# Will this change to a Trainium2 kernel pass its check?

The kernel runs 3 model parts in a row (w2v, aftf, olmo1) on the 8 cores of one Trainium2 chip. It is written with Tile and Bass and kept as a source tree under src/, which a build step joins into one file. The check builds it, runs it in the instruction-level simulator with the race detector on, and compares the outputs with a reference. The source before the change passes.

## The change

~~~diff
--- a/src/aftf/mlp.py
+++ b/src/aftf/mlp.py
@@ -10,10 +10,11 @@
     def up(self, i):
         nc, ps = self.env.nc, self.ups()
         for k in range(KT):
-            nc.tensor.matmul(ps[:], self.weights.up.view[:, k, i * P : (i + 1) * P], self.h[:, :, k, :], start=k == 0, stop=k == KT - 1)
+            last = nc.tensor.matmul(ps[:], self.weights.up.view[:, k, i * P : (i + 1) * P], self.h[:, :, k, :], start=k == 0, stop=k == KT - 1)
         nc.scalar.activation(self.hid[:, i, :], ps[:], ACT.Gelu_apprx_tanh, bias=self.b_up[:, i : i + 1])
         if i == HID_TILES - 1:
             self.weights.up.done()
+        return last
     def down(self, m):
         nc, ps = self.env.nc, self.downs()
         for i in range(HID_TILES):
--- a/src/common/stream.py
+++ b/src/common/stream.py
@@ -1,5 +1,7 @@
+from concourse import mybir
 from src.common.arena import SLOTS
 from src.common.base import BF16, P
+WAIT = mybir.DependencyInfo(mybir.DependencyClass.Sync, mybir.DependencyReason.DATA)
 SLOT = 4096
 class Block:
     def __init__(self, stream, srcs):
@@ -11,14 +13,17 @@
         return one
     def done(self):
         self.stream.release(self)
-def fetch(env, sem, tile, transfers, queue=None):
+def fetch(env, sem, tile, transfers, queue=None, behind=None):
     with env.tc.tile_critical(name="fetch", done={(sem, 16 * len(transfers)): [tile]}):
+        if behind is not None:
+            env.tc.add_manual_dep(env.tc.active_crit_inst, behind.ins.name, WAIT, reason="gate of the stream")
         for dst, src in transfers:
             (queue or env.nc.sync).dma_start(dst, src).then_inc(sem, 16)
 class Stream:
     def __init__(self, env, slots):
         self.env, self.slots, self.blocks, self.loaded, self.freed = env, slots, [], 0, 0
         self.sems = [env.tc.alloc_semaphore(f"slot{i}") for i in range(SLOTS)]
+        self.gate, self.paused = None, False
     def plan(self, loads):
         new = [Block(self, src if isinstance(src, list) else [src]) for src in loads]
         self.blocks += new
@@ -31,12 +36,22 @@
                 _, k, n = src.shape
                 block.views.append(slot[:, at : at + k * n].rearrange("p (k n) -> p k n", k=k))
                 at += k * n
-            fetch(self.env, self.sems[self.loaded % SLOTS], slot, list(zip(block.views, block.srcs)))
+            fetch(self.env, self.sems[self.loaded % SLOTS], slot, list(zip(block.views, block.srcs)), behind=self.gate)
             self.loaded += 1
     def release(self, block):
         block.over = True
         while self.freed < len(self.blocks) and self.blocks[self.freed].over:
             self.freed += 1
+        if not self.paused:
+            self.fill(self.freed + SLOTS)
+    def pause(self):
+        self.paused = True
+    def more(self, count, gate):
+        self.gate = gate
+        assert self.loaded + count <= self.freed + SLOTS
+        self.fill(self.loaded + count)
+    def resume(self, gate):
+        self.paused, self.gate = False, gate
         self.fill(self.freed + SLOTS)
 def row_tiles(w):
     return w[:, :].rearrange("(k p) n -> p k n", p=P)
--- a/src/olmo1/glu.py
+++ b/src/olmo1/glu.py
@@ -10,7 +10,7 @@
         for side in range(2):
             ps, w = banks[side](), blocks[i // 2 * 2 + side].view
             for k in range(KT2):
-                nc.tensor.matmul(ps[:], w[:, k, c], h[:, k, :], start=k == 0, stop=k == KT2 - 1)
+                last = nc.tensor.matmul(ps[:], w[:, k, c], h[:, k, :], start=k == 0, stop=k == KT2 - 1)
             sides.append(ps)
         silu = silus()
         nc.scalar.activation(silu[:], sides[0][:], ACT.Silu)
@@ -18,7 +18,7 @@
         if i % 2:
             blocks[i - 1].done()
             blocks[i].done()
-        between.get(i, lambda: None)()
+        between.get(i, lambda last: None)(last)
     return out
 def down_product(env, blocks, hid, part, t):
     nc = env.nc
--- a/src/schedule.py
+++ b/src/schedule.py
@@ -58,11 +58,11 @@
         env.cols.load(env, env.hold, 7, "rest", aftf_config.VECTORS + olmo1_config.VECTORS, env.nc.gpsimd)
         held["near"] = Near(env, side)
         held["rows"] = own.load_rows(env, side)
-    attend(env, more_loads, lambda: held["near"].exponentials(), w2v, lands.mix)
+    attend(env, more_loads, w2v, lands.mix)
     env.cols.turn(env, "w2v")
     env.cols.turn(env, "rest")
     near = held["near"]
-    near.turn()
+    near.exponentials()
     tail = arena.space("work")
     z = tail.tile([P, KT, OWN], F32, "w2v_z")
     h2 = tail.tile([P, KT, OWN], BF16, "w2v_h2")
@@ -83,6 +83,7 @@
     mlp(range(0, FULL), every, wide_hids, (0, 1, 2), True).run()
     own.add_bias(env, z)
     mlp(range(FULL, 8), NEXT, hids[NEXT.stop], (0, 1, 2), False).run()
+    env.stream.pause()
     rest = mlp(range(FULL, 8), REST, hids[REST.stop], (0, 1), True)
     output.add_up(env, acc, z, y, NEXT)
     x, a = y[:, :, NEXT], tail.over()
@@ -93,7 +94,9 @@
     norm.mean()
     norm.variance(load, then=tables.GELU)
     aftf_own.gather_norm(env, norm, h, lands.h1)
-    rest.step(10)
+    rest.step(4)
+    near.turn()
+    rest.step(6)
     f = Features(env, a.over(), aftf, lands.h1, near.turned)
     f.keys()
     f.values()
@@ -114,7 +117,8 @@
     flat = "p k t -> p (k t)"
     env.links.gather([(lands.h2[:].rearrange("p r k t -> p r (k t)"), o.h[:].rearrange(flat))], "R p f -> S p R f")
     m = SharedMlp(env, o.space.over(), aftf, lands.h2, env.cols["aftf_b_mup"])
-    for i in range(aftf_config.HID_TILES):
+    env.stream.more(5, m.up(0))
+    for i in range(1, aftf_config.HID_TILES):
         m.up(i)
     for i in range(KT):
         m.down(i)
@@ -133,7 +137,7 @@
     def load_residual():
         held["res"] = finish.residual(env, space, lands.y1)
         env.nc.sync.dma_start(env.outs[1][:, :], lands.y1)
-    hid = glu.hidden(env, space, olmo1.glu, h, {0: send_y1, 1: send_y0, 4: load_residual})
+    hid = glu.hidden(env, space, olmo1.glu, h, {0: lambda _: send_y1(), 1: lambda _: send_y0(), 2: env.stream.resume, 4: lambda _: load_residual()})
     env.links.store(held["sent"], [(env.outs[0][:, :], lands.y0)])
     return space, hid, held["res"]
 def last_part(env, weights, lands, state):
--- a/src/w2v/attend.py
+++ b/src/w2v/attend.py
@@ -1,12 +1,13 @@
 from src.common import tables
 from src.common.base import BF16, CORES, P
+from src.common.warm import warm
 from src.w2v.config import OWN
 from src.w2v.entry import Entry
 from src.w2v.maxima import Maxima
 from src.w2v.mixing import Mixing
 from src.w2v.qkv import Heads, Projection
 PROJECT = [
-    *(("T", 2), ("Q", 0, 0), ("K", 0, 0), ("V", 0, 0), ("T", 3), ("T", 4), ("T", 5), ("Q", 0, 1), ("K", 0, 1), ("V", 0, 1)),
+    *(("Q", 0, 0), ("K", 0, 0), ("V", 0, 0), ("T", 2), ("T", 3), ("T", 4), ("T", 5), ("Q", 0, 1), ("K", 0, 1), ("V", 0, 1)),
     *(("T", 6), ("M", 2), ("T", 7), ("M", 2), ("Q", 1, 0), ("M", 2), ("K", 1, 0), ("M", 2), ("V", 1, 0), ("M", 1), ("T", 8), ("M", 1)),
     *(("R", 0, 0), ("T", 9), ("M", 2), ("M", 2), ("Q", 1, 1), ("M", 2), ("K", 1, 1), ("M", 2), ("M", 2), ("V", 1, 1)),
 ]
@@ -20,10 +21,11 @@
     *(("E", 1, 0, 3), ("E", 1, 0, 4), ("E", 1, 1, 0), ("S", 1, 0), ("E", 1, 1, 1), ("F", 1, 0), ("S", 1, 1), ("E", 1, 1, 2), ("F", 1, 1)),
     *(("E", 1, 1, 3), ("E", 1, 1, 4), ("S", 1, 2), ("S", 1, 3), ("F", 1, 2), ("S", 1, 4), ("F", 1, 3), ("F", 1, 4)),
 ]
-def attend(env, more_loads, between, weights, own):
+def attend(env, more_loads, weights, own):
     tables.switch(env, tables.LOGEXP)
     work, ring = env.arena.space("work"), env.arena.space("ring", skip=env.arena.base_of_slot(8))
     entry = Entry(env, ring)
+    warm(env, 7, 4.5)
     entry.load(0, 2)
     env.stream.fill(1)
     entry.load(2, 5)
@@ -63,7 +65,6 @@
     for name in MIX_FIRST:
         step(name)
     mixing.more_banks()
-    between()
     for name in MIX_SECOND:
         step(name)
     env.links.scatter([(own[:], mix[:])], "R p S a -> S p R a")
~~~

## Review

The diff moves near.exponentials and near.turn in src/schedule.py and adds pause, more and resume around the weight stream. In which order do near.exponentials and near.turn now stand against tail, norm, Features and the MLP steps in src/schedule.py?

~~~text
$ cat -n src/schedule.py | sed -n '36,115p'
36	        env.stream = Stream(env, env.arena.space("ring").turns(SLOTS, [P, SLOT], BF16, "slot"))
37	        plan = env.stream.plan
38	        weights = (
39	            w2v_loads.Weights(plan(w2v_loads.loads(ins))),
40	            aftf_loads.Weights(plan(aftf_loads.loads(ins))),
41	            olmo1_loads.Weights(plan(olmo1_loads.loads(ins))),
42	        )
43	        lands = FirstLands(env)
44	        with session(env, lands, 3):
45	            state = first_part(env, weights, lands)
46	        lands = SecondLands(env)
47	        with session(env, lands, 5):
48	            state = second_part(env, weights, lands, state)
49	        lands = LastLands(env)
50	        with session(env, lands, 4):
51	            last_part(env, weights[2], lands, state)
52	def first_part(env, weights, lands):
53	    arena, (w2v, aftf, _) = env.arena, weights
54	    side = arena.space("lands", skip=12 * 1024)
55	    held = {}
56	    def more_loads():
57	        env.cols.load(env, env.hold, 6, "w2v", w2v_config.VECTORS, env.nc.gpsimd)
58	        env.cols.load(env, env.hold, 7, "rest", aftf_config.VECTORS + olmo1_config.VECTORS, env.nc.gpsimd)
59	        held["near"] = Near(env, side)
60	        held["rows"] = own.load_rows(env, side)
61	    attend(env, more_loads, lambda: held["near"].exponentials(), w2v, lands.mix)
62	    env.cols.turn(env, "w2v")
63	    env.cols.turn(env, "rest")
64	    near = held["near"]
65	    near.turn()
66	    tail = arena.space("work")
67	    z = tail.tile([P, KT, OWN], F32, "w2v_z")
68	    h2 = tail.tile([P, KT, OWN], BF16, "w2v_h2")
69	    y = env.hold.tile([P, KT, OWN], BF16, "y0")
70	    every = slice(0, OWN)
71	    hids = {c.stop: tail.turns(4, [P, c.stop - c.start], BF16, f"w2v_hid{c.start}_{c.stop}") for c in (NEXT, REST)}
72	    scratch = tail.over()
73	    zb = scratch.tile([P, KT, OWN], BF16, "w2v_zb")
74	    res = own.residual(env, scratch, *held["rows"])
75	    warm(env, 4, 1.5)
76	    own.out_project(env, w2v.w_o, lands.mix, res, z, zb)
77	    wide_hids = scratch.turns(4, [P, OWN], BF16, "w2v_hid")
78	    own.norm(env, scratch, z, zb, h2)
79	    acc = Accumulators(env, (5, 6, 7), OWN, "w2v_acc")
80	    def mlp(js, cols, hid, banks, release):
81	        ups = arena.banks(banks, [P, cols.stop - cols.start], F32, "w2v_up_ps")
82	        return Pass(env, w2v.mlp, h2[:, :, cols], env.cols["w2v_b_up"], acc, ups, hid, js, cols, release)
83	    mlp(range(0, FULL), every, wide_hids, (0, 1, 2), True).run()
84	    own.add_bias(env, z)
85	    mlp(range(FULL, 8), NEXT, hids[NEXT.stop], (0, 1, 2), False).run()
86	    rest = mlp(range(FULL, 8), REST, hids[REST.stop], (0, 1), True)
87	    output.add_up(env, acc, z, y, NEXT)
88	    x, a = y[:, :, NEXT], tail.over()
89	    load = tables.switch(env, tables.LOGEXP)
90	    norm = aftf_own.first_norm(env, a, x)
91	    h = a.tile([P, KT, 64], BF16, "aftf_h")
92	    mix = a.tile([P, aftf_config.TOKENS], BF16, "aftf_mix")
93	    norm.mean()
94	    norm.variance(load, then=tables.GELU)
95	    aftf_own.gather_norm(env, norm, h, lands.h1)
96	    rest.step(10)
97	    f = Features(env, a.over(), aftf, lands.h1, near.turned)
98	    f.keys()
99	    f.values()
100	    f.gates()
101	    rest.step(2)
102	    f.turns()
103	    rest.step(2)
104	    f.mix(mix[:])
105	    env.links.scatter([(lands.mix1[:], mix[:])], "R p (S a) -> S p R a")
106	    rest.run()
107	    output.add_up(env, acc, z, y, REST)
108	    o = aftf_own.Own(env, a.over(), x, aftf.w_o, lands.mix1)
109	    o.project()
110	    return o, y
111	def second_part(env, weights, lands, state):
112	    (_, aftf, olmo1), (o, y) = weights, state
113	    o.second_norm()
114	    flat = "p k t -> p (k t)"
115	    env.links.gather([(lands.h2[:].rearrange("p r k t -> p r (k t)"), o.h[:].rearrange(flat))], "R p f -> S p R f")
~~~

The new near.exponentials stands before tail = arena.space("work"), line 66, and near.turn falls inside rest.step(10), line 96, while acc holds banks 5, 6 and 7 and the ups of rest use banks 0 and 1. Which banks, bytes and engines does Near, reached from its name at line 59, use?

~~~text
$ cat -n src/aftf/near.py | sed -n '1,60p'
1	from src.common.base import ACT, ALU, AX, BF16, F32, P
2	from src.common.stream import fetch
3	from src.aftf.config import TILES, TOKENS
4	class Near:
5	    def __init__(self, env, space):
6	        self.env = env
7	        self.pos = space.tile([P, TILES, TOKENS], BF16, "pos")
8	        self.rows = space.tile([P, TILES, TOKENS], BF16, "near_rows")
9	        self.top = space.tile([P, TILES], F32, "pos_top")
10	        self.turned = env.hold.tile([P, TILES, TOKENS], BF16, "near_t")
11	        src = env.ins["aftf_pos"][:, :].rearrange("(t p) r -> p t r", p=P)
12	        fetch(env, env.tc.alloc_semaphore("pos"), self.pos, [(self.pos[:], src)], env.nc.gpsimd)
13	    def exponentials(self):
14	        nc, near = self.env.nc, self.rows
15	        nc.vector.tensor_reduce(self.top[:], self.pos[:], axis=AX.X, op=ALU.max, negate=True)
16	        for t in range(TILES):
17	            nc.scalar.activation(near[:, t, :], self.pos[:, t, :], ACT.Exp, bias=self.top[:, t : t + 1])
18	        pattern = [[P, TILES], [-1, TOKENS]]
19	        nc.gpsimd.affine_select(near[:], near[:], pattern=pattern, compare_op=ALU.is_ge, fill=0.0, base=0, channel_multiplier=1)
20	    def turn(self):
21	        for r in range(TILES):
22	            ps = self.env.arena.bank(4 + r % 2, [P, TILES, P], BF16, "near_turn")
23	            for t in range(r, TILES):
24	                self.env.nc.tensor.transpose(ps[:, t, :], self.rows[:, t, r * P : (r + 1) * P], self.env.consts.identity[:])
25	            self.env.nc.vector.tensor_copy(self.turned[:, r, r * P :], ps[:, r:, :].rearrange("p t c -> p (t c)"))
~~~

src/aftf/near.py line 22 takes banks 4 and 5 for near_turn, and lines 13 to 19 run exponentials on the vector, scalar and gpsimd engines. Bank 5 is also named for acc at src/schedule.py line 79, used by rest. Where are bank, banks and Accumulators defined, and which other calls take banks?

~~~text
$ grep -rnE '\.banks?\(|def banks?\(|class Accumulators|Accumulators\(|def (bank|space|over|turns|tile|step|add_up)\b|\.release\(' src
src/olmo1/finish.py:14:    ps = env.arena.bank(4 + t, [P, OUT], F32, "share_ps")
src/olmo1/glu.py:7:    banks = [arena.banks((2 * side, 2 * side + 1), [P, TOKENS], F32, f"glu_ps{side}") for side in range(2)]
src/olmo1/glu.py:26:        ps = env.arena.bank(4 * (1 - t % 2) + c, [P, BANK], F32, "down_ps")
src/schedule.py:79:    acc = Accumulators(env, (5, 6, 7), OWN, "w2v_acc")
src/schedule.py:81:        ups = arena.banks(banks, [P, cols.stop - cols.start], F32, "w2v_up_ps")
src/common/norm.py:30:        self.stat = lambda what: env.arena.bank(bank, [P, self.n], F32, f"{name}_{what}")
src/common/warm.py:5:    ps = env.arena.bank(bank, [P, BANK], F32, "warm_ps")
src/common/arena.py:22:    def space(self, zone, skip=0, size=None):
src/common/arena.py:26:    def bank(self, number, shape, dtype, name):
src/common/arena.py:29:    def banks(self, numbers, shape, dtype, name):
src/common/arena.py:30:        return Turns(lambda i: self.bank(numbers[i % len(numbers)], shape, dtype, name))
src/common/arena.py:45:    def tile(self, shape, dtype, name):
src/common/arena.py:47:    def turns(self, n, shape, dtype, name):
src/common/arena.py:50:    def over(self):
src/common/stream.py:13:        self.stream.release(self)
src/common/mlp.py:21:    def step(self, count=1):
src/common/project.py:2:class Accumulators:
src/common/project.py:6:        self.held = [env.arena.bank(b, [P, self.per, n], F32, f"{name}{i}") for i, b in enumerate(numbers)]
src/common/rows.py:4:    ps = env.arena.bank(bank, [tokens, KT, P], BF16, f"{name}_ps")
src/common/rows.py:11:    ps = env.arena.bank(bank, [P, KT, tokens], BF16, f"{name}_ps")
src/common/columns.py:21:        ps = env.arena.bank(bank, [P, total], BF16, f"turn_{group}")
src/aftf/near.py:22:            ps = self.env.arena.bank(4 + r % 2, [P, TILES, P], BF16, "near_turn")
src/aftf/mlp.py:8:        self.ups = env.arena.banks((2, 3), [P, TOKENS], F32, "aftf_up_ps")
src/aftf/mlp.py:9:        self.downs = env.arena.banks((4, 2, 3), [P, TOKENS], F32, "aftf_down_ps")
src/aftf/mlp.py:29:    def add_up(self, land, z, y):
src/aftf/mlp.py:30:        nc, ps = self.env.nc, self.env.arena.bank(4, [P, KT, OWN], F32, "aftf_sum_ps")
src/aftf/own.py:23:        acc = Accumulators(self.env, (3,), OWN, "aftf_o_ps")
src/aftf/features.py:12:        ps = self.env.arena.bank(bank, [P, TOKENS], F32, f"aftf_proj{j}")
src/aftf/features.py:33:        ps = self.env.arena.bank(bank, [P, TILES, P], BF16, f"{name}_turn")
src/aftf/features.py:37:    def turns(self):
src/aftf/features.py:42:        acc = self.env.arena.bank(bank, [P, TOKENS], F32, f"{name}_ps")
src/w2v/mixing.py:9:        self.ps = env.arena.banks((0, 2), [P, HEADS, BANK], F32, "exp_ps")
src/w2v/mixing.py:10:        self.sum = env.arena.banks((4,), [P, HEADS, E + 1], F32, "mix_ps")
src/w2v/mixing.py:11:        self.turn_ps = env.arena.banks((5,), [P, P], BF16, "mix_turn")
src/w2v/mixing.py:21:        self.sum = self.env.arena.banks((4, 6), [P, HEADS, E + 1], F32, "mix_ps")
src/w2v/mixing.py:22:        self.turn_ps = self.env.arena.banks((5, 7), [P, P], BF16, "mix_turn")
src/w2v/output.py:4:def add_up(env, acc, z, y, cols):
src/w2v/maxima.py:8:        self.ps = env.arena.banks((6, 7), [P, HALF], F32, "max_ps")
src/w2v/maxima.py:12:    def step(self, count):
src/w2v/maxima.py:23:        ps = self.env.arena.bank(5, [P, last - first, P], BF16, "max_turn")
(47 lines in all)
~~~

The grep puts bank at src/common/arena.py lines 26 to 30, and Accumulators at src/common/project.py lines 2 to 6 opens its banks once in the constructor and keeps them in held. How is a bank tile allocated, and how do space, tile, over and the base_of_slot arithmetic place bytes?

~~~text
$ cat -n src/common/arena.py | sed -n '1,60p'
1	from math import prod
2	from concourse import mybir
3	from src.common.base import KIB
4	SLOT_BYTES = 8 * KIB
5	SLOTS = 16
6	ZONES = dict(hold=11 * KIB, lands=24 * KIB + 512, work=44 * KIB, ring=SLOTS * SLOT_BYTES)
7	LIMIT = 207 * KIB + 768
8	ALIGN = 32
9	BANK_BYTES = 2 * KIB
10	class Arena:
11	    def __init__(self, stack, tc):
12	        assert sum(ZONES.values()) <= LIMIT, sum(ZONES.values())
13	        self.sbuf = stack.enter_context(tc.sbuf_pool(name="arena", bufs=1))
14	        self.psum = stack.enter_context(tc.psum_pool(name="banks", bufs=1))
15	        self.base, at = {}, 0
16	        for name, size in ZONES.items():
17	            self.base[name] = at
18	            at += size
19	    @staticmethod
20	    def base_of_slot(n):
21	        return n * SLOT_BYTES
22	    def space(self, zone, skip=0, size=None):
23	        end = self.base[zone] + (ZONES[zone] if size is None else skip + size)
24	        assert end <= self.base[zone] + ZONES[zone]
25	        return Space(self, zone, self.base[zone] + skip, end)
26	    def bank(self, number, shape, dtype, name):
27	        assert number * BANK_BYTES + prod(shape[1:]) * mybir.dt.size(dtype) <= 8 * BANK_BYTES
28	        return self.psum.tile(shape, dtype, name=name, offset=number * BANK_BYTES)
29	    def banks(self, numbers, shape, dtype, name):
30	        return Turns(lambda i: self.bank(numbers[i % len(numbers)], shape, dtype, name))
31	class Turns:
32	    def __init__(self, make):
33	        self.make, self.count = make, 0
34	    def __call__(self):
35	        self.count += 1
36	        return self.make(self.count - 1)
37	class Space:
38	    def __init__(self, arena, zone, at, end):
39	        self.arena, self.zone, self.at, self.end = arena, zone, at, end
40	    def _take(self, shape, dtype):
41	        at, size = self.at, prod(shape[1:]) * mybir.dt.size(dtype)
42	        self.at += -(-size // ALIGN) * ALIGN
43	        assert self.at <= self.end, f"{self.zone}: {self.at - self.end} bytes too many"
44	        return at
45	    def tile(self, shape, dtype, name):
46	        return self.arena.sbuf.tile(shape, dtype, name=name, offset=self._take(shape, dtype))
47	    def turns(self, n, shape, dtype, name):
48	        places = [self._take(shape, dtype) for _ in range(n)]
49	        return Turns(lambda i: self.arena.sbuf.tile(shape, dtype, name=name, offset=places[i % n]))
50	    def over(self):
51	        return Space(self.arena, self.zone, self.at, self.end)
~~~

The grep puts Accumulators at src/common/project.py lines 2 to 6, built at src/schedule.py line 79 with banks 5, 6 and 7 before near.turn in the new order. When are its matmuls started and stopped, and until when do the tiles in held stay in use?

~~~text
$ cat -n src/common/project.py | sed -n '1,40p'
1	from src.common.base import BANK, F32, KT, P
2	class Accumulators:
3	    def __init__(self, env, numbers, n, name):
4	        self.n, self.per = n, BANK // n
5	        assert len(numbers) * self.per >= KT
6	        self.held = [env.arena.bank(b, [P, self.per, n], F32, f"{name}{i}") for i, b in enumerate(numbers)]
7	    def __getitem__(self, m):
8	        return self.held[m // self.per][:, m % self.per, :]
9	    def opens_bank(self, m):
10	        return m % self.per == 0
11	    def drain(self, fn):
12	        for i, bank in enumerate(self.held):
13	            m = slice(i * self.per, min((i + 1) * self.per, KT))
14	            if m.start < KT:
15	                fn(bank[:, : m.stop - m.start, :], m)
16	def project(env, acc, weights, act):
17	    for m in range(KT):
18	        for k in range(KT):
19	            env.nc.tensor.matmul(acc[m], weights(k)[:, m * P : (m + 1) * P], act(k), start=k == 0, stop=k == KT - 1)
~~~

src/common/arena.py line 28 puts a bank tile at an explicit offset of one PSUM pool, and src/common/project.py line 6 holds bank 5 until drain, so near_turn with r odd would lie on a live acc tile. What does the library do with a tile placed over a live older tile: wait for its release, or release it by itself?

~~~text
$ grep -rnE 'overlap.*(tile|offset|release)|release.*(overlap|last use|last reader)|released tile|after (it was )?release|def tile\(|TileRelease|tile_release' lib/concourse
(library or docs, not printed)
~~~

The grep named lib/concourse/tile_autobufs.py lines 3614 and 3791 and lib/concourse/tile.py line 1581, but its matching lines did not settle what a pinned tile over a live tile does; the grep for banks puts step at src/common/mlp.py line 21. Which acc tiles does rest write before and after step(4), so that bank 5 is still in use when near.turn is called?

~~~text
$ cat -n src/common/mlp.py | sed -n '1,50p'
1	from src.common.base import ACT, KT, P
2	from src.common.stream import row_tiles
3	HID = 4096
4	BLOCK = 512
5	TILES = BLOCK // P
6	HID_TILES = HID // P
7	def mlp_loads(w_up, w_down):
8	    up, down, loads = row_tiles(w_up), row_tiles(w_down), []
9	    for j in range(HID // BLOCK):
10	        loads.append(up[:, :, j * BLOCK : (j + 1) * BLOCK])
11	        loads.append(down[:, j * TILES : (j + 1) * TILES, :])
12	    return loads
13	class Pass:
14	    LEAD = 2
15	    def __init__(self, env, blocks, h, b_up, acc, ups, hids, js=range(HID // BLOCK), cols=slice(None), release=True):
16	        self.env, self.blocks, self.h, self.b_up, self.acc, self.cols = env, blocks, h, b_up, acc, cols
17	        self.ups, self.hids, self.release, self.at, self.open = ups, hids, release, 0, {}
18	        self.tiles = [j * TILES + i for j in js for i in range(TILES)]
19	    def left(self):
20	        return len(self.tiles) + self.LEAD - self.at
21	    def step(self, count=1):
22	        for _ in range(min(count, self.left())):
23	            if self.at < len(self.tiles):
24	                self._up(self.tiles[self.at])
25	            if self.at >= self.LEAD:
26	                self._down(self.tiles[self.at - self.LEAD])
27	            self.at += 1
28	    def run(self):
29	        self.step(self.left())
30	        return self
31	    def _up(self, t):
32	        nc, (j, i), ps = self.env.nc, divmod(t, TILES), self.ups()
33	        w = self.blocks[2 * j].view
34	        for k in range(KT):
35	            nc.tensor.matmul(ps[:], w[:, k, i * P : (i + 1) * P], self.h[:, k, :], start=k == 0, stop=k == KT - 1)
36	        hid = self.open[t] = self.hids()
37	        nc.scalar.activation(hid[:], ps[:], ACT.Gelu_apprx_tanh, bias=self.b_up[:, t : t + 1])
38	    def _down(self, t):
39	        nc, (j, i), hid = self.env.nc, divmod(t, TILES), self.open.pop(t)
40	        w = self.blocks[2 * j + 1].view
41	        for m in range(KT):
42	            start = t == 0 and self.acc.opens_bank(m)
43	            out = self.acc[m][:, self.cols]
44	            nc.tensor.matmul(out, w[:, i, m * P : (m + 1) * P], hid[:], start=start, stop=t == HID_TILES - 1, skip_group_check=True)
45	        if self.release and i == TILES - 1:
46	            self.blocks[2 * j].done()
47	            self.blocks[2 * j + 1].done()
~~~

src/common/mlp.py lines 41 to 44 write acc[m] for every m in range(KT) at each _down, so held[0] in bank 5 is written again by the steps after step(4). What do the docs say of a tile placed by offset over another tile that is still used later, and when is a tile released?

~~~text
$ grep -rnE 'offset|overlap|[Rr]eleas|deadlock' docs
(library or docs, not printed)
~~~

The printed doc lines left that open: docs/SKILL.md line 167 names offset for a Tile kernel that is short of SBUF or PSUM while some of its tiles do not live at the same time. The library grep pointed to def tile at lib/concourse/tile.py line 1581. What does its offset argument do when the bytes belong to a tile that has later users?

~~~text
$ cat -n lib/concourse/tile.py | sed -n '1581,1660p'
(library or docs, not printed)
~~~

That function opens a pool of its own and shows no offset argument, so the question on pinned tiles stays unanswered. The same library grep pointed to two methods named tile at lib/concourse/tile_rust.pyi lines 111 and 220. Does the offset parameter there state when a later tile takes the bytes and what happens to the earlier tile's users?

~~~text
$ cat -n lib/concourse/tile_rust.pyi | sed -n '105,184p'
(library or docs, not printed)
~~~

The stub at lib/concourse/tile_rust.pyi line 128 only lists offset and explains nothing, while docs/SKILL.md line 167 names the topic as pool.tile with offset. Does any docs page say how the release of a live tile orders a later tile pinned on its bytes, and what the build reports when it cannot?

~~~text
$ grep -rnE 'offset=[N0-9a-z]+\)|pinned|last (use|user|access|reader)|[Dd]eadlock.*(tile|pool|release|slot|schedul)|(tile|pool|slot|schedul).*[Dd]eadlock' docs
(library or docs, not printed)
~~~

Docs page programming-models/02-tile.md says at line 48 that the first write of a tile placed with offset waits for the last use of the tiles written before it on those bytes, and at line 206, for a manual_schedule region, that the build ends in a deadlock when an instruction wants a pool slot that nothing but a later instruction on its own engine gives back. Does src keep that written order, is aftf TILES above 1, and are OWN, KT and FULL such that bank 5 stays used?

~~~text
$ grep -rnE 'manual_schedule|^ *(TILES|TOKENS|OWN|KT|FULL|BANK|NEXT|REST|D|FULL, NEXT, REST)( =|,)|_schedule|tile_wait|FULL =|add_up\(|acc\.drain|near\.turned|turned\b' src
src/olmo1/config.py:2:TOKENS = 256
src/olmo1/config.py:8:OWN = 64
src/schedule.py:34:        st.enter_context(tc.manual_schedule(engines={ENG.PE, ENG.SP, ENG.Activation, ENG.DVE}))
src/schedule.py:87:    output.add_up(env, acc, z, y, NEXT)
src/schedule.py:97:    f = Features(env, a.over(), aftf, lands.h1, near.turned)
src/schedule.py:107:    output.add_up(env, acc, z, y, REST)
src/schedule.py:123:    m.add_up(lands.share, o.z, y1)
src/common/base.py:5:D = 1024
src/common/base.py:6:KT = D // P
src/common/base.py:15:BANK = 512
src/common/mlp.py:5:TILES = BLOCK // P
src/common/columns.py:10:        turned = self.tiles[group] = env.hold.tile([P, total], F32, f"cols_{group}")
src/common/columns.py:15:            self.views[n] = turned[:, at : at + rows[n]]
src/common/columns.py:18:        self.staged[group] = (stage, turned, total, bank)
src/common/columns.py:20:        nc, (stage, turned, total, bank) = env.nc, self.staged.pop(group)
src/common/columns.py:23:        nc.vector.tensor_copy(turned[:], ps[:])
src/aftf/config.py:2:TOKENS = 512
src/aftf/config.py:3:TILES = TOKENS // P
src/aftf/config.py:4:OWN = 64
src/aftf/near.py:10:        self.turned = env.hold.tile([P, TILES, TOKENS], BF16, "near_t")
src/aftf/near.py:25:            self.env.nc.vector.tensor_copy(self.turned[:, r, r * P :], ps[:, r:, :].rearrange("p t c -> p (t c)"))
src/aftf/mlp.py:29:    def add_up(self, land, z, y):
src/aftf/own.py:25:        acc.drain(lambda ps, m: nc.vector.tensor_tensor(self.z[:, m, :], ps, self.res[:, m, :], ALU.add))
src/w2v/config.py:2:TOKENS = 1280
src/w2v/config.py:3:TILES = TOKENS // P
src/w2v/config.py:14:OWN = TAIL + EVEN + ODD
src/w2v/config.py:15:REST = slice(0, TAIL + EVEN)
src/w2v/config.py:16:NEXT = slice(TAIL + EVEN, OWN)
src/w2v/config.py:18:FULL = 4
src/w2v/output.py:4:def add_up(env, acc, z, y, cols):
src/w2v/output.py:5:    acc.drain(lambda ps, m: env.nc.vector.tensor_tensor(y[:, m, cols], ps[:, :, cols], z[:, m, cols], ALU.add))
src/w2v/own.py:33:    acc.drain(add)
src/w2v/qkv.py:41:        turned = env.arena.bank(5, [P, 4], BF16, "bias_turn")
src/w2v/qkv.py:42:        nc.tensor.transpose(turned[:, 0:3], self.rows[:], env.consts.identity[0:3, 0:3])
src/w2v/qkv.py:43:        nc.vector.tensor_copy(own[:], turned[:, 0:3])
src/w2v/entry.py:12:        self.turned = env.arena.banks((0, 1), [P, KT, P], BF16, "turned")
src/w2v/entry.py:23:        unit, ps = self.units(), self.turned()
~~~

The grep answered yes to written order (src/schedule.py line 34 includes PE and DVE), gave aftf TILES = TOKENS // P with TOKENS 512, and FULL = 4; the value of w2v OWN and P was not shown. The second transpose target, bank 5, lies over held[0], still written by rest and drained at line 107. Does the build report the cycle of waits that the printed lines point to?

## Verdict

1. The change moves near.turn() from src/schedule.py line 65, before acc exists, to between rest.step(4) and rest.step(6). 2. src/aftf/near.py line 22 takes bank 4 + r % 2, so r = 1 takes bank 5. src/common/arena.py line 28 pins the tile there. 3. acc at src/schedule.py line 79 holds banks 5, 6 and 7; src/common/project.py line 6 opens held[0] on bank 5 once. 4. src/common/mlp.py lines 41 to 44 write acc[m] for every m at each _down. With FULL = 4, rest covers 16 hidden tiles plus a lead of 2, so step(4) has done 2 downs of 16. The other 14 and the drain at src/schedule.py line 107 follow near.turn. 5. Before, written order put near.turn ahead of acc. Now the first near_turn write in bank 5 waits for held[0] to be released, which later PE matmuls and the DVE drain must precede. 6. src/schedule.py line 34 fixes PE and DVE to written order, so the transpose stands ahead of the matmuls it waits for; the documented result is a refusal with a deadlock. This weighs most and likely fires. 7. Still open, not read to the end: the stream gate and its pause counts, the warm bank 7 in attend, the reordered PROJECT list, and the lifetime of near_rows in the lands zone. They are weighed below the cycle.

Forecast: deadlock.

## The check

~~~text
tile_stack_w2v_aftf_olmo1.py: 37 modules, 1214 lines
E   concourse.bass_interp.DeadlockException: Deadlock detected!
E   Tile near_turn_2073 (needed by I-2074, InstMatmult from src/aftf/near.py:24) is waiting for a slot of tag 'offset=10240 bytes=2048 bufs=1 align_bytes=32' of pool 'banks' (bufs=1); all of that tag's slots are held by w2v_acc0_1304.
E   If the tiles on a line above must be live at the same time, raise bufs= for their tag or give some of them another tag.
E   If tiles on the same bytes must be live at the same time, give one of them other bytes, for example with offset= or a larger ring window.
Core 0 deadlocked waiting for tile slot near_turn_2073 (space=PSUM, bytes=262144, tag=Some("offset=10240 bytes=2048 bufs=1 align_bytes=32_banks_98")) in I-2074
(cores stuck: [0]; every core's waits and its program are in check.log)
1 failed
~~~

## Finding the cause

The result confirmed the cycle: near_turn at src/aftf/near.py line 24 waits for offset 10240, held by w2v_acc0. A bank that is free between rest.step(4) and rest.step(6) is needed in place of 5. Which banks does the norm opened at src/schedule.py line 90 by aftf_own.first_norm use, and what in src/aftf/own.py takes others?

~~~text
$ cat -n src/aftf/own.py | sed -n '1,50p'
1	from src.common import tables
2	from src.common.base import ALU, BF16, F32, KT, P
3	from src.common.norm import FeatureNorm
4	from src.common.project import Accumulators, project
5	from src.aftf.config import EPS, OWN
6	def first_norm(env, space, x):
7	    return FeatureNorm(env, space, 3, x, x, EPS, "aftf_fn", env.cols["aftf_g_a"], env.cols["aftf_b_a"])
8	def gather_norm(env, norm, h, land):
9	    norm.finish(h)
10	    flat = "p k t -> p (k t)"
11	    env.links.gather([(land[:].rearrange("p r k t -> p r (k t)"), h[:].rearrange(flat))], "R p f -> S p R f")
12	class Own:
13	    def __init__(self, env, space, x, w_o, mix):
14	        self.env, self.space, self.w_o, self.own = env, space, w_o, mix
15	        wide = [P, KT, OWN]
16	        self.res, self.z = space.tile(wide, F32, "aftf_res"), space.tile(wide, F32, "aftf_z")
17	        self.zb, self.h = space.tile(wide, BF16, "aftf_zb"), space.tile(wide, BF16, "aftf_h2")
18	        env.nc.gpsimd.tensor_tensor(self.res[:], x, env.cols["aftf_b_o"].unsqueeze(2).broadcast_to(wide), ALU.add)
19	        cols = env.cols
20	        self.norm = FeatureNorm(env, space, 4, self.z[:], self.zb, EPS, "aftf_fn2", cols["aftf_g_m"], cols["aftf_b_m"])
21	    def project(self):
22	        nc = self.env.nc
23	        acc = Accumulators(self.env, (3,), OWN, "aftf_o_ps")
24	        project(self.env, acc, lambda k: self.w_o[k // 4].view[:, k % 4, :], lambda k: self.own[:, k, :])
25	        acc.drain(lambda ps, m: nc.vector.tensor_tensor(self.z[:, m, :], ps, self.res[:, m, :], ALU.add))
26	        nc.scalar.copy(self.zb[:], self.z[:])
27	        for block in self.w_o:
28	            block.done()
29	    def second_norm(self):
30	        cols, wide = self.env.cols, [P, KT, OWN]
31	        load = tables.switch(self.env, tables.LOGEXP)
32	        self.norm.mean()
33	        self.norm.variance(load, then=tables.GELU)
34	        self.norm.finish(self.h)
35	        self.env.nc.gpsimd.tensor_tensor(self.z[:], self.z[:], cols["aftf_b_mdown"].unsqueeze(2).broadcast_to(wide), ALU.add)
~~~

src/aftf/own.py line 7 gives FeatureNorm bank 3, and line 9 calls norm.finish before rest.step(4), while Own takes banks 3 and 4 after rest.run. When are the stat tiles in bank 3, opened at src/common/norm.py line 30, last used, relative to mean, variance and finish?

~~~text
$ cat -n src/common/norm.py | sed -n '18,75p'
18	            nc.vector.bn_aggr(mv[:, i, :], stats[:, i].rearrange("p h s -> p (h s)"))
19	        inverse_std(self.env, rstd[:], mv[:, :, 1], eps)
20	        return [(mv[:, i, 0:1], rstd[:, i : i + 1]) for i in range(self.pair)]
21	class FeatureNorm:
22	    HALVES = (slice(0, KT // 2), slice(KT // 2, KT))
23	    def __init__(self, env, space, bank, z, zb, eps, name, gain=None, bias=None):
24	        self.env, self.z, self.zb, self.eps, self.n, self.gain, self.bias = env, z, zb, eps, z.shape[2], gain, bias
25	        wide = [P, KT, self.n]
26	        self.c = space.tile(wide, F32, f"{name}_centred")
27	        self.cg = self.c if gain is None else space.tile(wide, F32, f"{name}_gained")
28	        self.sq = space.tile(wide, BF16, f"{name}_square")
29	        self.rstd = space.tile([P, self.n], F32, f"{name}_rstd")
30	        self.stat = lambda what: env.arena.bank(bank, [P, self.n], F32, f"{name}_{what}")
31	    def _average(self, x, what):
32	        out = self.stat(what)
33	        for k in range(KT):
34	            self.env.nc.tensor.matmul(out[:], self.env.consts.mean[:], x[:, k, :], start=k == 0, stop=k == KT - 1)
35	        return out
36	    def _spread(self, row):
37	        return row.unsqueeze(1).broadcast_to([P, KT // 2, self.n])
38	    def mean(self, warm=None):
39	        nc, mean = self.env.nc, self._average(self.zb, "mean")
40	        for half in self.HALVES:
41	            nc.vector.tensor_tensor(self.c[:, half, :], self.z[:, half, :], self._spread(mean[:]), ALU.subtract)
42	            nc.scalar.activation(self.sq[:, half, :], self.c[:, half, :], ACT.Square)
43	        if warm:
44	            warm()
45	        for half in self.HALVES if self.gain is not None else ():
46	            g = self.gain[:, half].unsqueeze(2).broadcast_to([P, KT // 2, self.n])
47	            nc.vector.tensor_tensor(self.cg[:, half, :], self.c[:, half, :], g, ALU.mult)
48	    def variance(self, load=None, then=None):
49	        var = self._average(self.sq, "var")
50	        first, last = inverse_std(self.env, self.rstd[:], var[:], self.eps)
51	        if load is not None:
52	            tables.after(self.env, first, load)
53	        return tables.switch(self.env, then, behind=last) if then else None
54	    def finish(self, out):
55	        nc = self.env.nc
56	        for half in self.HALVES:
57	            nc.vector.tensor_tensor(out[:, half, :], self.cg[:, half, :], self._spread(self.rstd[:]), ALU.mult)
58	        for k in range(KT if self.bias is not None else 0):
59	            if k < KT // 2:
60	                nc.scalar.activation(out[:, k, :], out[:, k, :], ACT.Identity, bias=self.bias[:, k : k + 1])
61	            else:
62	                nc.vector.tensor_scalar(out[:, k, :], out[:, k, :], self.bias[:, k : k + 1], None, ALU.add)
~~~

Bank 3 is last read by inverse_std in variance, src/common/norm.py line 50; finish reads no stat tile, so bank 3 is free before near.turn in written order. Which banks does Features take in keys, values, gates, turns and mix of src/aftf/features.py, and where is near.turned read?

~~~text
$ cat -n src/aftf/features.py | sed -n '1,75p'
1	from src.common.base import ACT, ALU, AX, BF16, F32, KT, P
2	from src.aftf.config import TILES, TOKENS
3	class Features:
4	    def __init__(self, env, space, weights, h, near_t):
5	        self.env, self.weights, self.h, self.near_t = env, weights, h, near_t
6	        flat = [P, TOKENS]
7	        self.heavy, self.held = space.tile(flat, BF16, "heavy"), space.tile(flat, BF16, "heavy_v")
8	        self.gate, self.gated, self.inv = (space.tile(flat, F32, n) for n in ("gate", "gated", "den_inv"))
9	        self.rows = {n: space.tile([P, TILES, P], BF16, f"{n}_rows") for n in ("num", "den")}
10	        self.columns = {n: space.tile([P, 1], F32, n) for n in ("k_top", "k_shift", "half_bq")}
11	    def _project(self, j, bank):
12	        ps = self.env.arena.bank(bank, [P, TOKENS], F32, f"aftf_proj{j}")
13	        for k in range(KT):
14	            self.env.nc.tensor.matmul(ps[:], self.weights.kvq.views[j][:, k, :], self.h[:, :, k, :], start=k == 0, stop=k == KT - 1)
15	        return ps
16	    def keys(self):
17	        nc, b, ps = self.env.nc, self.env.cols["aftf_b_k"][:, 0:1], self._project(0, 3)
18	        top, shift = self.columns["k_top"], self.columns["k_shift"]
19	        nc.vector.tensor_reduce(top[:], ps[:], axis=AX.X, op=ALU.max)
20	        nc.vector.tensor_tensor(top[:], top[:], b, ALU.add)
21	        nc.vector.tensor_tensor(shift[:], b, top[:], ALU.subtract)
22	        nc.scalar.activation(self.heavy[:], ps[:], ACT.Exp, bias=shift[:])
23	    def values(self):
24	        ps = self._project(1, 4)
25	        self.env.nc.vector.scalar_tensor_tensor(self.held[:], ps[:], self.env.cols["aftf_b_v"][:, 0:1], self.heavy[:], ALU.add, ALU.mult)
26	    def gates(self):
27	        nc, ps, half = self.env.nc, self._project(2, 3), self.columns["half_bq"]
28	        nc.gpsimd.tensor_scalar(half[:], self.env.cols["aftf_b_q"][:, 0:1], 0.5, None, ALU.mult)
29	        nc.scalar.activation(self.gate[:], ps[:], ACT.Tanh, bias=half[:], scale=0.5)
30	        nc.gpsimd.tensor_scalar(self.gate[:], self.gate[:], 1.0, 0.5, ALU.add, ALU.mult)
31	        self.weights.kvq.done()
32	    def _turn(self, x, name, bank):
33	        ps = self.env.arena.bank(bank, [P, TILES, P], BF16, f"{name}_turn")
34	        for t in range(TILES):
35	            self.env.nc.tensor.transpose(ps[:, t, :], x[:, t * P : (t + 1) * P], self.env.consts.identity[:])
36	        return ps
37	    def turns(self):
38	        den, num = self._turn(self.heavy, "den", 4), self._turn(self.held, "num", 3)
39	        self.env.nc.scalar.copy(self.rows["den"][:], den[:])
40	        self.env.nc.vector.tensor_copy(self.rows["num"][:], num[:])
41	    def _sum(self, name, bank):
42	        acc = self.env.arena.bank(bank, [P, TOKENS], F32, f"{name}_ps")
43	        for r in range(TILES):
44	            c = slice(r * P, TOKENS)
45	            self.env.nc.tensor.matmul(acc[:, c], self.rows[name][:, r, :], self.near_t[:, r, c], start=r == 0, stop=r == TILES - 1, skip_group_check=True)
46	        return acc
47	    def mix(self, out):
48	        nc = self.env.nc
49	        den = self._sum("den", 4)
50	        nc.vector.reciprocal(self.inv[:], den[:])
51	        num = self._sum("num", 3)
52	        nc.vector.tensor_tensor(self.gated[:], num[:], self.gate[:], ALU.mult)
53	        nc.vector.tensor_tensor(out, self.gated[:], self.inv[:], ALU.mult)
~~~

src/aftf/features.py takes banks 3 and 4 first at lines 17 and 24, after near.turn, and reads near_t at line 45 in _sum, which mix calls, so 4 and 3 serve near_turn. The rows of Near lie in the lands zone above 12 KiB. Which other tiles lie in the lands zone, and where does lands.h1 land, written before the new near.turn?

~~~text
$ grep -rnE '"lands"|class \w*Lands|h1\b|mix1\b|FirstLands|def load_rows|def residual' src
src/olmo1/finish.py:4:def residual(env, space, y1_rows):
src/schedule.py:15:from src.common.lands import FirstLands, LastLands, SecondLands
src/schedule.py:43:        lands = FirstLands(env)
src/schedule.py:54:    side = arena.space("lands", skip=12 * 1024)
src/schedule.py:96:    aftf_own.gather_norm(env, norm, h, lands.h1)
src/schedule.py:100:    f = Features(env, a.over(), aftf, lands.h1, near.turned)
src/schedule.py:108:    env.links.scatter([(lands.mix1[:], mix[:])], "R p (S a) -> S p R a")
src/schedule.py:111:    o = aftf_own.Own(env, a.over(), x, aftf.w_o, lands.mix1)
src/common/lands.py:2:class FirstLands:
src/common/lands.py:4:        space = env.arena.space("lands")
src/common/lands.py:6:        self.h1 = space.tile([P, CORES, KT, 64], BF16, "land_h1")
src/common/lands.py:7:        self.mix1 = space.tile([P, CORES, 64], BF16, "land_mix1")
src/common/lands.py:9:        return [self.mix[:], self.h1[:], self.mix1[:]]
src/common/lands.py:10:class SecondLands:
src/common/lands.py:12:        nc, space = env.nc, env.arena.space("lands")
src/common/lands.py:20:class LastLands:
src/common/lands.py:22:        space = env.arena.space("lands")
src/w2v/own.py:9:def load_rows(env, space):
src/w2v/own.py:17:def residual(env, space, rows, tail):
~~~

FirstLands is set at src/common/lands.py lines 2 to 9, with mix, h1 and mix1 in the lands zone from its start. Do those tiles end below 12 KiB, where Near's pos begins, or do gathered bytes fall on rows that the moved transposes still read?

~~~text
$ cat -n src/common/lands.py | sed -n '1,32p'
1	from src.common.base import BF16, CORES, D, KT, P
2	class FirstLands:
3	    def __init__(self, env):
4	        space = env.arena.space("lands")
5	        self.mix = space.tile([P, CORES, 160], BF16, "land_mix")
6	        self.h1 = space.tile([P, CORES, KT, 64], BF16, "land_h1")
7	        self.mix1 = space.tile([P, CORES, 64], BF16, "land_mix1")
8	    def all(self):
9	        return [self.mix[:], self.h1[:], self.mix1[:]]
10	class SecondLands:
11	    def __init__(self, env):
12	        nc, space = env.nc, env.arena.space("lands")
13	        self.h2 = space.tile([P, CORES, KT, 64], BF16, "land_h2")
14	        self.share = space.tile([P, CORES, KT * 64], BF16, "land_share")
15	        self.unit = space.tile([P, CORES, KT, 64], BF16, "land_unit")
16	        self.y0 = nc.dram_tensor("land_y0", [1280, D], BF16)[:, :]
17	        self.y1 = nc.dram_tensor("land_y1", [512, D], BF16)[:, :]
18	    def all(self):
19	        return [self.h2[:], self.share[:], self.unit[:], self.y0, self.y1]
20	class LastLands:
21	    def __init__(self, env):
22	        space = env.arena.space("lands")
23	        self.share = [space.tile([P, CORES, 256], BF16, f"land_share{t}") for t in range(2)]
24	        self.y2 = [space.tile([P, CORES, 256], BF16, f"land_y2_{t}") for t in range(2)]
25	    def all(self):
26	        return [t[:] for t in (*self.share, *self.y2)]
~~~

The cause is already bound to bank 5. Where do the pieces of the stream, kvq, pause, more, resume, and the done calls between rest.run and glu appear in src?

~~~text
$ grep -rnE '\.done\(\)|stream\.(pause|more|resume|fill|plan)|def loads|loads\.append|active_crit_inst|behind=' src
src/olmo1/glu.py:19:            blocks[i - 1].done()
src/olmo1/glu.py:20:            blocks[i].done()
src/olmo1/loads.py:5:def loads(ins):
src/schedule.py:37:        plan = env.stream.plan
src/schedule.py:86:    env.stream.pause()
src/schedule.py:120:    env.stream.more(5, m.up(0))
src/schedule.py:140:    hid = glu.hidden(env, space, olmo1.glu, h, {0: lambda _: send_y1(), 1: lambda _: send_y0(), 2: env.stream.resume, 4: lambda _: load_residual()})
src/common/norm.py:53:        return tables.switch(self.env, then, behind=last) if then else None
src/common/stream.py:16:def fetch(env, sem, tile, transfers, queue=None, behind=None):
src/common/stream.py:19:            env.tc.add_manual_dep(env.tc.active_crit_inst, behind.ins.name, WAIT, reason="gate of the stream")
src/common/stream.py:39:            fetch(self.env, self.sems[self.loaded % SLOTS], slot, list(zip(block.views, block.srcs)), behind=self.gate)
src/common/tables.py:6:def switch(env, name, behind=None):
src/common/mlp.py:10:        loads.append(up[:, :, j * BLOCK : (j + 1) * BLOCK])
src/common/mlp.py:11:        loads.append(down[:, j * TILES : (j + 1) * TILES, :])
src/common/mlp.py:46:            self.blocks[2 * j].done()
src/common/mlp.py:47:            self.blocks[2 * j + 1].done()
src/aftf/mlp.py:16:            self.weights.up.done()
src/aftf/mlp.py:26:            self.weights.down.done()
src/aftf/own.py:28:            block.done()
src/aftf/features.py:31:        self.weights.kvq.done()
src/aftf/loads.py:2:def loads(ins):
src/w2v/own.py:35:        block.done()
src/w2v/loads.py:3:def loads(ins):
src/w2v/attend.py:30:    env.stream.fill(1)
src/w2v/attend.py:32:    env.stream.fill(8)
src/w2v/attend.py:63:    weights.qkv.done()
src/w2v/attend.py:64:    env.stream.fill(16)
~~~

The lands tiles end at 2560 + 8192 + 1024 = 11776 bytes (KT = 8 from P = 128), taken from src/common/lands.py lines 5 to 7, below the 12288 of line 54 in src/schedule.py, so they share no bytes with near_rows; the grep left the gate counts unsettled. Does the check pass once near_turn alternates between banks 4 and 3?

The message names near_turn, needed by the transpose at src/aftf/near.py line 24, waiting for the slot at offset 10240, which is bank 5, held by w2v_acc0. Line 22 takes bank 4 + r % 2, so r = 1 takes bank 5. The change moved near.turn between rest.step(4) and rest.step(6) in src/schedule.py. There acc, opened on banks 5, 6 and 7 at line 79, is still to be written by later steps of rest, src/common/mlp.py line 44, and drained by add_up after rest.run. PE keeps written order by manual_schedule, line 34, so the transpose waits for a release that stands behind it. Bank 3 is last read before this point by inverse_std in norm.variance, and next taken in f.keys after it.

~~~diff
--- a/src/aftf/near.py
+++ b/src/aftf/near.py
@@ -19,7 +19,7 @@
         nc.gpsimd.affine_select(near[:], near[:], pattern=pattern, compare_op=ALU.is_ge, fill=0.0, base=0, channel_multiplier=1)
     def turn(self):
         for r in range(TILES):
-            ps = self.env.arena.bank(4 + r % 2, [P, TILES, P], BF16, "near_turn")
+            ps = self.env.arena.bank(4 - r % 2, [P, TILES, P], BF16, "near_turn")
             for t in range(r, TILES):
                 self.env.nc.tensor.transpose(ps[:, t, :], self.rows[:, t, r * P : (r + 1) * P], self.env.consts.identity[:])
             self.env.nc.vector.tensor_copy(self.turned[:, r, r * P :], ps[:, r:, :].rearrange("p t c -> p (t c)"))
~~~

The tile-slot cycle on bank 5 should disappear, because banks 4 and 3 hold no live tile between rest.step(4) and f.keys. The check likely passes; the gate of the stream in second_part, whose counts were not read to the end, is the part most likely to show another failure.

~~~text
tile_stack_w2v_aftf_olmo1.py: 37 modules, 1214 lines
Relative error of output 0 in the simulator: 3.455e-03
Relative error of output 1 in the simulator: 4.605e-03
Relative error of output 2 in the simulator: 5.628e-03
1 passed
~~~

## Why

The change moves near.turn() in src/schedule.py from before acc is opened to between rest.step(4) and rest.step(6). Line 22 of src/aftf/near.py took bank 4 + r % 2, so near_turn for r = 1 asked for bank 5, where w2v_acc0 was still to be written by later steps of rest and drained by add_up for REST. With PE in the manual_schedule, the transpose stood ahead of those matmuls while waiting for their tile's slot. Tile's scheduler stopped the build, naming near_turn and w2v_acc0 at offset 10240. Changing only that line to 4 - r % 2 made the check pass. Here near_turn failed on bank 5 between steps of rest that write w2v_acc0 there; it held on bank 5 before acc was opened, and between those steps on banks 4 and 3.

Read before the verdict: src/schedule.py:36-115, src/aftf/near.py:1-60, src/common/arena.py:1-60, src/common/project.py:1-40, src/common/mlp.py:1-50, lib/concourse/tile.py:1581-1660, lib/concourse/tile_rust.pyi:105-184.
